# Will this change to a Trainium2 kernel pass its check?

The kernel runs 3 model parts in a row (ast, sdxl, stablelm) on the 8 cores of one Trainium2 chip. It is written with Tile and Bass and kept as a source tree under src/, which a build step joins into one file. The check builds it, runs it in the instruction-level simulator with the race detector on, and compares the outputs with a reference. The source before the change passes.

## The change

~~~diff
--- a/src/schedule.py
+++ b/src/schedule.py
@@ -10,7 +10,7 @@
 from src.sdxl.config import D as SDXL_D
 from src.stablelm import layer as stablelm_layer
 from src.stablelm.config import D as LM_D
-Y1_EARLY = 512
+Y1_EARLY = [(0, 512), (512, 1024)]
 def run(stack, tc, ins, outs):
     env = Env(tc, ins, outs)
     mem = env.mem = Arena(stack, tc, plan.buffers(), plan.stages(), plan.LATE)
@@ -44,16 +44,17 @@
         env.net.to_rows("y0", y0[:, :AST_D], arrival)
         env.net.store("y0", outs[0])
     def done(b):
-        if b == 0:
-            env.net.to_rows("y1", y1, c1=Y1_EARLY)
+        if b < len(Y1_EARLY):
+            env.net.to_rows("y1", y1, None, *Y1_EARLY[b])
     stats = sdxl.run(
         y0, stats, y1, at_queries=lambda: lm.scoped(lm.tables.build),
         next_layer=(lambda: lm.scoped(lm.load_first), at_gates, lambda: lm.scoped(lm.fold_first), lm.aside, done))
     def send_y1(arrival):
-        env.net.to_rows("y1", y1, arrival, Y1_EARLY, SDXL_D)
+        early = Y1_EARLY[-1][1]
+        env.net.to_rows("y1", y1, arrival, early, SDXL_D)
         def store():
-            env.net.store("y1", outs[1], arrival, c1=Y1_EARLY)
-            env.net.store("y1", outs[1], None, Y1_EARLY, SDXL_D)
+            env.net.store("y1", outs[1], arrival, 0, early)
+            env.net.store("y1", outs[1], None, early, SDXL_D)
         return store
     lm.run(y1, stats, send_y1)
 
~~~

## Review

The diff turns Y1_EARLY into two column ranges and calls env.net.to_rows for y1 from done(0) and done(1) instead of done(0) alone. Where are to_rows and store defined, and which lines of src/ call them or call done?

~~~text
$ grep -rnE 'to_rows|Y1_EARLY|\bdone\b|net\.store|def store|"y1"' src
src/sdxl/ffn.py:7:def run(env, x, stats, cols, row, out, loads, at_gates, waiting, aside, done):
src/sdxl/ffn.py:26:        done(b)
src/schedule.py:13:Y1_EARLY = 512
src/schedule.py:44:        env.net.to_rows("y0", y0[:, :AST_D], arrival)
src/schedule.py:45:        env.net.store("y0", outs[0])
src/schedule.py:46:    def done(b):
src/schedule.py:48:            env.net.to_rows("y1", y1, c1=Y1_EARLY)
src/schedule.py:51:        next_layer=(lambda: lm.scoped(lm.load_first), at_gates, lambda: lm.scoped(lm.fold_first), lm.aside, done))
src/schedule.py:53:        env.net.to_rows("y1", y1, arrival, Y1_EARLY, SDXL_D)
src/schedule.py:54:        def store():
src/schedule.py:55:            env.net.store("y1", outs[1], arrival, c1=Y1_EARLY)
src/schedule.py:56:            env.net.store("y1", outs[1], None, Y1_EARLY, SDXL_D)
src/common/section.py:18:        self.env, self.name, self.done = env, name, {}
src/common/section.py:27:        self.critical = self.env.tc.tile_critical(name=self.name, done=self.done)
src/common/section.py:35:                self.done.setdefault(key, []).extend(tiles)
src/common/section.py:36:            self.done.setdefault((steps.sem, steps.count), [])
src/common/spreadffn.py:19:    biases, done = [cols[key] for key in keys], []
src/common/spreadffn.py:24:                s.dve.wait(nc.tensor, done[n - DEPTH])
src/common/spreadffn.py:32:                s.dve.wait(nc.scalar, done[n - 3])
src/common/spreadffn.py:37:            done.append(s.dve.did(nc.vector.scalar_tensor_tensor(out, view(up), biases[1][:, m : m + 1], view(gelu), op0=ALU.add, op1=ALU.mult)))
src/common/stream.py:39:        with env.tc.tile_critical(name="stream", done={(sem, 16 * len(copies)): [slot[:]]}):
src/common/small.py:21:        with env.tc.tile_critical(name=self.name, done={(sem, 16 * len(self.loads)): [t[:] for t in self.tiles]}):
src/common/plan.py:15:RESULTS = {"y0": (768, 768), "y1": (768, 1280)}
src/common/exchange.py:26:    def to_rows(self, name, y, behind=None, c0=0, c1=None):
src/common/exchange.py:28:    def store(self, name, out, marker=None, c0=0, c1=None):
~~~

The grep places to_rows and store in src/common/exchange.py, at lines 26 and 28, and the call done(b) at src/sdxl/ffn.py line 26. What do to_rows and store do with behind, marker, c0 and c1, and what memory, queue and semaphore do they use?

~~~text
$ cat -n src/common/exchange.py | sed -n '1,60p'
1	from src.common.env import BF16, CORES, P
2	from src.common.order import after
3	GROUPS = [list(range(CORES))]
4	class Net:
5	    def __init__(self, env, stack, regions, results, exchanges):
6	        self.env = env
7	        self.tiles = {name: env.mem.tile(name, [P, size // 2], BF16) for name, size in regions.items()}
8	        self.results = {name: env.nc.dram_tensor(name, list(shape), BF16) for name, shape in results.items()}
9	        outs = [tile[:] for tile in self.tiles.values()] + [r[:, :] for r in self.results.values()]
10	        self.cc = stack.enter_context(env.tc.collective(replica_groups=GROUPS, shared_outs=outs, sems=exchanges))
11	        self.free = list(self.cc.sems)
12	    def region(self, name, n, at=0, rows=P):
13	        return self.tiles[name][:rows, at : at + n]
14	    def send(self, out, own, behind=None, **pattern):
15	        sem = self.free.pop(0)
16	        inc = self.cc.remote_dma_broadcast_einops(out, own, remote_sem=sem, **pattern)
17	        if behind is not None:
18	            after(self.env, self.cc.last_trigger, behind)
19	        return sem, inc, out
20	    def arrived(self, sem, inc, out):
21	        return self.cc.wait_inc(sem, inc, acquire=[out])
22	    def gather(self, out, own, pattern, behind=None, **sizes):
23	        return self.arrived(*self.send(out, own, behind, repeat=pattern, sizes=sizes or None))
24	    def scatter(self, out, own, pattern, behind=None, **sizes):
25	        return self.arrived(*self.send(out, own, behind, rearrange=pattern, sizes=sizes or None))
26	    def to_rows(self, name, y, behind=None, c0=0, c1=None):
27	        self.gather(self.results[name][:, c0:c1], y[:, c0:c1], "R p f -> S (R p) f", behind)
28	    def store(self, name, out, marker=None, c0=0, c1=None):
29	        dma = self.env.nc.sync.dma_start(out=out[:, c0:c1], in_=self.results[name][:, c0:c1], max_dma_last_dim=4096)
30	        if marker is not None:
31	            after(self.env, dma, marker)
~~~

The same grep shows done(b) called at src/sdxl/ffn.py line 26, inside run. In which order do the loop of b, the writes of the output y1 and the call of done stand, and which columns of the output are written before each call?

~~~text
$ cat -n src/sdxl/ffn.py | sed -n '1,50p'
1	from src.common import acttables, norm, spreadffn
2	from src.common.env import BF16, P
3	from src.common.norm import Stats
4	from src.common.warm import keep_warm
5	from src.sdxl.config import ARRIVAL, D, DOWN_BLOCKS, DOWN_CUTS, DOWN_PLACES, EPS, KT, MINE, UP_CUTS
6	PLACES = ("r2a", "r2b")
7	def run(env, x, stats, cols, row, out, loads, at_gates, waiting, aside, done):
8	    env.stream.narrow(env.mem.late_end)
9	    weights = [env.stream.load(env.ins["sdxl_w_" + n], UP_CUTS, chunk=D) for n in ("gate", "up")]
10	    w_down = env.stream.load(env.ins["sdxl_w_down"], DOWN_CUTS, run=1)
11	    loads()
12	    hT = env.mem.tile("hT", [P, 6, KT, 16], BF16)
13	    norm.to_features(env, x, D, stats, EPS, lambda: cols["g_m"], lambda: cols["b_m"], hT[:].rearrange("p i k t -> p k i t"), busy=10)
14	    acttables.use(env, acttables.GELU)
15	    landed, arrival = spreadffn.share(env, hT, KT, PLACES, spreadffn.THIRD)
16	    env.stream.hold_for(arrival)
17	    at_gates(arrival)
18	    waiting()
19	    keep_warm(env, ARRIVAL)
20	    hid = spreadffn.hidden(env, landed, PLACES, spreadffn.THIRD, KT, MINE // P, weights, cols, ("b_gate", "b_up"), aside)
21	    acttables.use(env, acttables.EXP)
22	    stats = Stats(env, out.shape[0])
23	    def extra(b):
24	        if b in again:
25	            stats.add(again[b])
26	        done(b)
27	    again = {0: out[:, :512], 1: out[:, 512:768]}
28	    spreadffn.down(env, x, row, hid, w_down, DOWN_BLOCKS, DOWN_PLACES, out, stats, extra)
29	    return stats
~~~

src/common/exchange.py lines 15 and 26-27 show that each to_rows pops one semaphore from a list filled from the argument exchanges, and src/sdxl/ffn.py lines 23-28 show done(b) called from extra, which is passed to spreadffn.down. Where is the number of exchanges set, where do further pops through gather, scatter and send stand, and where are DOWN_BLOCKS and DOWN_PLACES set?

~~~text
$ grep -rnE 'exchanges|EXCHANGES|Net\(|\.gather\(|\.scatter\(|\.send\(|\.arrived\(|to_rows\(|\.free\b|DOWN_BLOCKS|DOWN_PLACES|spreadffn\.share|\.share\(' src
src/sdxl/config.py:22:DOWN_BLOCKS = [(0, 512), (512, 1024), (1024, 1280)]
src/sdxl/config.py:23:DOWN_PLACES = ("r0a", "r0b", "r1a")
src/sdxl/memory.py:28:        self.arrival = self.env.net.gather(out.rearrange("p (r f) -> p r f", r=CORES), own[:], "R p f -> S p R f")
src/sdxl/ffn.py:5:from src.sdxl.config import ARRIVAL, D, DOWN_BLOCKS, DOWN_CUTS, DOWN_PLACES, EPS, KT, MINE, UP_CUTS
src/sdxl/ffn.py:15:    landed, arrival = spreadffn.share(env, hT, KT, PLACES, spreadffn.THIRD)
src/sdxl/ffn.py:28:    spreadffn.down(env, x, row, hid, w_down, DOWN_BLOCKS, DOWN_PLACES, out, stats, extra)
src/schedule.py:18:    env.net = Net(env, stack, plan.REGIONS, plan.RESULTS, plan.EXCHANGES)
src/schedule.py:44:        env.net.to_rows("y0", y0[:, :AST_D], arrival)
src/schedule.py:48:            env.net.to_rows("y1", y1, c1=Y1_EARLY)
src/schedule.py:53:        env.net.to_rows("y1", y1, arrival, Y1_EARLY, SDXL_D)
src/common/spreadffn.py:11:        arrival = env.net.gather(part, hT[:, i0:i1].rearrange("p i k t -> p (i k t)"), "R p f -> S p R f", arrival)
src/common/spreadffn.py:60:        env.net.scatter(got[b], part[:], "R (S j) i d -> S (i j) R d", j=16)
src/common/selfattention.py:17:    halves, arrival = spreadffn.share(env, hT, kt, HALVES, spreadffn.HALVES)
src/common/selfattention.py:34:        arrival = back.send(name, tile)
src/common/plan.py:16:EXCHANGES = 36
src/common/headsplit.py:44:        return self.env.net.scatter(self.landed[name], mixed[:], "R (S j) i d -> S (i j) R d", j=16)
src/common/exchange.py:5:    def __init__(self, env, stack, regions, results, exchanges):
src/common/exchange.py:10:        self.cc = stack.enter_context(env.tc.collective(replica_groups=GROUPS, shared_outs=outs, sems=exchanges))
src/common/exchange.py:11:        self.free = list(self.cc.sems)
src/common/exchange.py:15:        sem = self.free.pop(0)
src/common/exchange.py:23:        return self.arrived(*self.send(out, own, behind, repeat=pattern, sizes=sizes or None))
src/common/exchange.py:25:        return self.arrived(*self.send(out, own, behind, rearrange=pattern, sizes=sizes or None))
src/common/exchange.py:26:    def to_rows(self, name, y, behind=None, c0=0, c1=None):
src/common/exchange.py:27:        self.gather(self.results[name][:, c0:c1], y[:, c0:c1], "R p f -> S (R p) f", behind)
src/stablelm/enter.py:14:            arrivals.append(env.net.gather(half, zT[:, g * HALF : (g + 1) * HALF, :].rearrange("p k t -> p (k t)"), "R p f -> S p R f", arrivals[0] if g else None))
src/stablelm/enter.py:19:    env.net.scatter(slices, x[:], "R p (S c) -> S p R c", arrivals[1])
src/stablelm/attention.py:129:        env.net.gather(part, units.own[i][:].rearrange("p m t -> p (m t)"), "R p f -> S p R f")
src/stablelm/out.py:19:        env.net.gather(every, own[:n], "R p c -> S p R c")
~~~

src/sdxl/ffn.py line 28 passes extra, which calls done(b), into spreadffn.down; the first grep showed the file src/common/spreadffn.py with lines up to 37. At which point of each block b does down call extra, and which engine writes which columns of out before it?

~~~text
$ cat -n src/common/spreadffn.py | sed -n '1,75p'
1	from src.common.env import ACT, ALU, BF16, CORES, F32, P, TOK
2	from src.common.order import pipeline
3	from src.common.section import Section
4	HALVES, THIRD = ((0, 3), (3, 6)), ((0, 2), (2, 6))
5	TILES = CORES * TOK // P
6	DEPTH = 4
7	def share(env, hT, kt, places, parts):
8	    landed, arrival = [], None
9	    for place, (i0, i1) in zip(places, parts):
10	        part = env.net.region(place, CORES * kt * 16 * (i1 - i0)).rearrange("p (r f) -> p r f", r=CORES)
11	        arrival = env.net.gather(part, hT[:, i0:i1].rearrange("p i k t -> p (i k t)"), "R p f -> S p R f", arrival)
12	        landed.append(part.rearrange("p r (i k t) -> p k i r t", k=kt, t=16))
13	    return landed, arrival
14	def hidden(env, landed, places, parts, kt, tiles, weights, cols, keys, aside):
15	    nc, mem = env.nc, env.mem
16	    hid = mem.tile("hid", [P, tiles, TOK // 16, CORES, 16], BF16)
17	    banks = [[mem.bank([P, 512], F32) for _ in weights] for _ in range(DEPTH)]
18	    gelus = [mem.tile("gelu", [P, 512], F32) for _ in range(3)]
19	    biases, done = [cols[key] for key in keys], []
20	    with Section(env, "hidden", ("pe", "act", "dve")) as s:
21	        for n, (a, m) in enumerate((a, m) for a in range(2) for m in range(tiles)):
22	            (i0, i1), view = parts[a], lambda t: t[:, : P * (parts[a][1] - parts[a][0])].rearrange("p (i t) -> p i t", t=P)
23	            if n >= DEPTH:
24	                s.dve.wait(nc.tensor, done[n - DEPTH])
25	            for w, ps in zip(weights, banks[n % DEPTH]):
26	                for k in range(kt):
27	                    last = nc.tensor.matmul(view(ps), lhsT=w.at(k, m * P, (m + 1) * P), rhs=landed[a][:, k], start=k == 0, stop=k == kt - 1)
28	                s.pe.did(last)
29	            (gate, up), gelu = banks[n % DEPTH], gelus[n % 3]
30	            s.pe.wait(nc.scalar, 2 * n + 1)
31	            if n >= 3:
32	                s.dve.wait(nc.scalar, done[n - 3])
33	            gated = s.act.did(nc.scalar.activation(view(gelu), view(gate), ACT.Gelu_apprx_tanh, bias=biases[0][:, m : m + 1]))
34	            s.pe.wait(nc.vector, 2 * n + 2)
35	            s.act.wait(nc.vector, gated)
36	            out = hid[:, m, i0:i1].rearrange("p i s t -> p i (s t)")
37	            done.append(s.dve.did(nc.vector.scalar_tensor_tensor(out, view(up), biases[1][:, m : m + 1], view(gelu), op0=ALU.add, op1=ALU.mult)))
38	            aside(n, s)
39	        s.pe.release(*(env.net.tiles[place] for place in places), *(slot for w in weights for _, _, slot in w.pieces))
40	        s.dve.release(hid, cols.tile, *(ps for pair in banks for ps in pair), *gelus)
41	    return hid
42	def down(env, x, row, hid, w, blocks, places, out, stats, extra=None):
43	    nc, mem, tiles, got = env.nc, env.mem, hid.shape[1], {}
44	    def product(b):
45	        n0, n1 = blocks[b]
46	        part, banks = mem.tile("part", [P, TILES, n1 - n0], BF16), [mem.bank([P, n1 - n0], F32) for _ in range(TILES)]
47	        with Section(env, "down", ("pe", "act", "dve")) as s:
48	            for i, ps in enumerate(banks):
49	                for k in range(tiles):
50	                    last = nc.tensor.matmul(ps[:], lhsT=hid[:, k, i].rearrange("p s j -> p (s j)"), rhs=w.at(k, n0, n1), start=k == 0, stop=k == tiles - 1)
51	                s.pe.did(last)
52	                steps, engine = ((s.dve, nc.vector), (s.act, nc.scalar))[i % 2]
53	                s.pe.wait(engine, i + 1)
54	                steps.did(env.copy(part[:, i, :], ps[:], "act" if i % 2 else "dve"))
55	                steps.release(ps)
56	            s.act.release(part)
57	            s.dve.release(part)
58	            s.pe.release(hid, *(slot for _, _, slot in w.pieces))
59	        got[b] = env.net.region(places[b], CORES * (n1 - n0), rows=TOK).rearrange("p (r d) -> p r d", r=CORES)
60	        env.net.scatter(got[b], part[:], "R (S j) i d -> S (i j) R d", j=16)
61	    def total(b):
62	        n0, n1 = blocks[b]
63	        ps = mem.bank([TOK, n1 - n0], F32)
64	        row.add(ps[:], n0, n1)
65	        for r in range(CORES):
66	            nc.tensor.matmul(ps[:], lhsT=env.ident[:TOK, :TOK], rhs=got[b][:, r, :], start=False, stop=r == CORES - 1)
67	        nc.vector.tensor_tensor(out[:, n0:n1], ps[:], x[:, n0:n1], op=ALU.add)
68	        stats.add(out[:, n0:n1])
69	        if extra:
70	            extra(b)
71	    pipeline([(product, 0), (total, 2)], len(blocks))
~~~

src/common/spreadffn.py lines 67-70 write out[:, n0:n1] and call extra afterwards, and src/sdxl/config.py line 22 gives blocks 0 and 1 the ranges 0-512 and 512-1024, so each early send follows its writer. src/common/plan.py line 16 sets EXCHANGES to 36. Open hazards are semaphores running out, the send order behind the exchanges, and the store's cover. What does the plan say of regions and counts?

~~~text
$ cat -n src/common/plan.py | sed -n '1,60p'
1	from src.ast import plan as ast_plan
2	from src.common.env import P
3	from src.sdxl import plan as sdxl_plan
4	from src.stablelm import plan as stablelm_plan
5	SHARED = {
6	    "ident": (2 * P, 1), "eps": (64, 2), "ones": (2 * 3 * 96, 1), "one": (2, 1), "fuel": (2 * 512, 1), "stats": (6 * 4 * 5, 2), "mv": (8, 4), "rstd": (4, 4),
7	    "top": (32, 6), "sums": (32, 4), "inv": (32, 4),
8	}
9	UNTIL = {
10	    "queries": (2 * 10 * 2 * 96, 1, "sdxl.cross"), "pT": (2 * 6 * P, 3, "sdxl.attend"),
11	    "both": (12, 1, "sdxl.attend"), "mine": (8, 1, "sdxl.attend"), "units": (2 * 15 * P, 1, "sdxl.attend"),
12	}
13	REGIONS = {"r0a": 8192, "r0b": 8192, "r1a": 4096, "r2a": 5120, "r2b": 10240} | {"r1b": 4096, "r3a": 4096, "r3b": 2560, "r4": 1024}
14	LATE = "sdxl.gate_up"
15	RESULTS = {"y0": (768, 768), "y1": (768, 1280)}
16	EXCHANGES = 36
17	def stages():
18	    return ["setup", *ast_plan.STAGES, *sdxl_plan.STAGES, *stablelm_plan.STAGES]
19	def buffers():
20	    order = stages()
21	    out = {("", name): (size, copies, order[0], order[-1]) for name, (size, copies) in SHARED.items()}
22	    out |= {("", name): (size, copies, order[0], last) for name, (size, copies, last) in UNTIL.items()}
23	    out |= {("", name): (size, 1, order[0], order[-1]) for name, size in REGIONS.items()}
24	    return out | ast_plan.buffers() | sdxl_plan.buffers() | stablelm_plan.buffers()
~~~

src/schedule.py lines 44-56 hold the sends and stores of y0 and y1, and src/common/exchange.py line 15 takes one semaphore for each send. Which layers does src/schedule.py run, in which order, and what are arrival and at_gates there?

~~~text
$ cat -n src/schedule.py | sed -n '1,62p'
1	from src.ast import layer as ast_layer
2	from src.ast.config import D as AST_D
3	from src.common import acttables, consts, plan
4	from src.common.arena import Arena
5	from src.common.env import BF16, F32, SBUF_BYTES, TOK, Env
6	from src.common.exchange import Net
7	from src.common.small import Small
8	from src.common.stream import Stream
9	from src.sdxl import layer as sdxl_layer
10	from src.sdxl.config import D as SDXL_D
11	from src.stablelm import layer as stablelm_layer
12	from src.stablelm.config import D as LM_D
13	Y1_EARLY = 512
14	def run(stack, tc, ins, outs):
15	    env = Env(tc, ins, outs)
16	    mem = env.mem = Arena(stack, tc, plan.buffers(), plan.stages(), plan.LATE)
17	    env.stream = Stream(env, mem.early_end, SBUF_BYTES)
18	    env.net = Net(env, stack, plan.REGIONS, plan.RESULTS, plan.EXCHANGES)
19	    env.pid = env.nc.sync.partition_id()
20	    stack.enter_context(tc.manual_schedule())
21	    acttables.use(env, acttables.EXP)
22	    first, rest, others = Small(env, "small0"), Small(env, "small1"), Small(env, "small2")
23	    consts.build(env)
24	    x, stats = ast_layer.enter(env)
25	    vectors = ast_layer.Vectors(env, first, rest)
26	    sdxl, lm = sdxl_layer.Layer(env, others), stablelm_layer.Layer(env, others)
27	    asts = [ast_layer.Layer(env, i, vectors) for i in range(2)]
28	    env.stream.between = {1: rest} | {4 + i: group for i, group in enumerate(others.split(2))}
29	    lm.folded.clear()
30	    x, stats, weights = asts[0].attention(x, stats, waiting=lambda: consts.build_late(env))
31	    mem.scope = "ast0"
32	    x, stats = asts[0].ffn(x, stats, weights, mem.tile("x_end", [TOK, AST_D], F32))
33	    x, stats, weights = asts[1].attention(x, stats)
34	    lm.scoped(lm.tables.prepare)
35	    mem.scope = "ast"
36	    y0 = mem.tile("y0", [TOK, SDXL_D], BF16)
37	    for cols in (sdxl.cols, lm.cols):
38	        cols.get(next(iter(cols.at)))
39	    _, stats = asts[1].ffn(x, stats, weights, y0, again=(slice(0, 384), slice(384, 512)))
40	    mem.scope = "lm"
41	    y1 = mem.tile("x2", [TOK, LM_D], BF16)
42	    def at_gates(arrival):
43	        lm.scoped(lm.load_rest)
44	        env.net.to_rows("y0", y0[:, :AST_D], arrival)
45	        env.net.store("y0", outs[0])
46	    def done(b):
47	        if b == 0:
48	            env.net.to_rows("y1", y1, c1=Y1_EARLY)
49	    stats = sdxl.run(
50	        y0, stats, y1, at_queries=lambda: lm.scoped(lm.tables.build),
51	        next_layer=(lambda: lm.scoped(lm.load_first), at_gates, lambda: lm.scoped(lm.fold_first), lm.aside, done))
52	    def send_y1(arrival):
53	        env.net.to_rows("y1", y1, arrival, Y1_EARLY, SDXL_D)
54	        def store():
55	            env.net.store("y1", outs[1], arrival, c1=Y1_EARLY)
56	            env.net.store("y1", outs[1], None, Y1_EARLY, SDXL_D)
57	        return store
58	    lm.run(y1, stats, send_y1)
~~~

The grep of the pops shows gather, scatter and send inside spreadffn, selfattention, headsplit, sdxl/memory and stablelm files, each of which may run several times. Which lines call the functions that hold these pops, and over which loops, so that the sum can be set against 36?

~~~text
$ grep -rnE 'selfattention|headsplit|HeadSplit|spreadffn\.|memory\.|enter\.|out\.run|HALF\b|HALVES|\.land|landed|\bback\b|\bfor .* in .*(units|groups|parts|range\(2\)|blocks|GROUPS)|attention\.' src
src/sdxl/self_attention.py:1:from src.common import norm, selfattention
src/sdxl/self_attention.py:12:    x, stats = selfattention.run(
src/sdxl/config.py:1:from src.common.headsplit import Split
src/sdxl/layer.py:2:from src.common import selfattention
src/sdxl/layer.py:8:        ins, env.mem.scope, self.source = env.ins, "sdxl", memory.Memory(env)
src/sdxl/layer.py:16:        own = selfattention.load(env, SPLIT, KT, *(env.ins["sdxl_w_" + n] for n in "qkv"))
src/sdxl/layer.py:17:        x, stats, w_cq = self_attention.run(env, x, stats, own, self.source, cols, rows["b_o"], at_queries)
src/sdxl/layer.py:18:        x, stats = cross_attention.run(env, x, stats, w_cq, self.source, cols, rows["b_co"])
src/sdxl/ffn.py:15:    landed, arrival = spreadffn.share(env, hT, KT, PLACES, spreadffn.THIRD)
src/sdxl/ffn.py:20:    hid = spreadffn.hidden(env, landed, PLACES, spreadffn.THIRD, KT, MINE // P, weights, cols, ("b_gate", "b_up"), aside)
src/sdxl/ffn.py:28:    spreadffn.down(env, x, row, hid, w_down, DOWN_BLOCKS, DOWN_PLACES, out, stats, extra)
src/schedule.py:27:    asts = [ast_layer.Layer(env, i, vectors) for i in range(2)]
src/common/norm.py:32:    banks = [mem.bank([P, -(-kt // 2), t], BF16) for _ in range(2)]
src/common/spreadffn.py:4:HALVES, THIRD = ((0, 3), (3, 6)), ((0, 2), (2, 6))
src/common/spreadffn.py:8:    landed, arrival = [], None
src/common/spreadffn.py:9:    for place, (i0, i1) in zip(places, parts):
src/common/spreadffn.py:12:        landed.append(part.rearrange("p r (i k t) -> p k i r t", k=kt, t=16))
src/common/spreadffn.py:13:    return landed, arrival
src/common/spreadffn.py:14:def hidden(env, landed, places, parts, kt, tiles, weights, cols, keys, aside):
src/common/spreadffn.py:21:        for n, (a, m) in enumerate((a, m) for a in range(2) for m in range(tiles)):
src/common/spreadffn.py:27:                    last = nc.tensor.matmul(view(ps), lhsT=w.at(k, m * P, (m + 1) * P), rhs=landed[a][:, k], start=k == 0, stop=k == kt - 1)
src/common/stream.py:67:        widths = {name: sum(src.shape[1] for src in sources) for name, sources in parts.items()}
src/common/stream.py:69:        for name, sources in parts.items():
src/common/selfattention.py:4:from src.common.headsplit import HALVES, TILES, Back
src/common/selfattention.py:17:    halves, arrival = spreadffn.share(env, hT, kt, HALVES, spreadffn.HALVES)
src/common/selfattention.py:24:    heads = Projections(env, split, halves, [env.net.tiles[r] for r in HALVES], kt, own, bias)
src/common/selfattention.py:32:    back = Back(env, split)
src/common/selfattention.py:34:        arrival = back.send(name, tile)
src/common/selfattention.py:39:    attend.turn_full(env, back.landed["full"], mixT[:, :n], bias_v[0])
src/common/selfattention.py:40:    turn_rest = lambda: attend.turn_shared(env, back.landed["shared"], mixT[:, n:], bias_v[1])
src/common/consts.py:2:from src.common import headsplit
src/common/consts.py:18:    headsplit.build(env)
src/common/headsplit.py:4:HALF = TOK // 2
src/common/headsplit.py:6:HALVES = ("r0a", "r0b")
src/common/headsplit.py:39:        self.landed = {
src/common/headsplit.py:41:            "shared": env.net.region(SHARED, CORES * HEAD, rows=HALF).rearrange("t (r d) -> t r d", r=CORES),
src/common/headsplit.py:44:        return self.env.net.scatter(self.landed[name], mixed[:], "R (S j) i d -> S (i j) R d", j=16)
src/common/ownheads.py:2:from src.common.headsplit import THIRDS, TILES
src/common/ownheads.py:12:        self.flat = [mem.tile("flat", [P, THIRDS, kt, P], BF16) for _ in range(2)]
src/common/attend.py:2:from src.common.headsplit import HALF, TILES
(75 lines in all)
~~~

The plan gives 36 exchanges and schedule.py shows two AST layers, one SDXL run and one LM run; the previous grep was cut at 40 of 75 lines, so it does not give the whole list of loops. Which lines call the back sends, the share and down steps, the y0 or AST feed-forward exchange, and the loops over units and outputs that decide the sum?

~~~text
$ grep -rnE 'Back\(|back\.send|spreadffn|selfattention\.run|def send|for name, tile in|in enumerate\(units|def (exchange|gather|share|send|scatter|deliver|finish)|(OUT|DOWN|VOCAB|UNIT|PART|PIECE|CUT|GROUP)S? = |units\.own|net\.(region|tiles)|\.sems|PLACES =' src
src/sdxl/self_attention.py:12:    x, stats = selfattention.run(
src/sdxl/config.py:18:O_CUTS = [(0, 4, 0, D), (4, 8, 0, D), (8, 10, 0, D)]
src/sdxl/config.py:19:SQUARE_CUTS = [(0, KT, 0, D // 2), (0, KT, D // 2, D)]
src/sdxl/config.py:20:UP_CUTS = [(0, 5, 0, MINE), (5, 10, 0, MINE)]
src/sdxl/config.py:21:DOWN_CUTS = [(0, 3, 0, D), (3, 5, 0, D)]
src/sdxl/config.py:23:DOWN_PLACES = ("r0a", "r0b", "r1a")
src/sdxl/memory.py:27:        out = self.env.net.region(region, D)
src/sdxl/ffn.py:1:from src.common import acttables, norm, spreadffn
src/sdxl/ffn.py:6:PLACES = ("r2a", "r2b")
src/sdxl/ffn.py:15:    landed, arrival = spreadffn.share(env, hT, KT, PLACES, spreadffn.THIRD)
src/sdxl/ffn.py:20:    hid = spreadffn.hidden(env, landed, PLACES, spreadffn.THIRD, KT, MINE // P, weights, cols, ("b_gate", "b_up"), aside)
src/sdxl/ffn.py:28:    spreadffn.down(env, x, row, hid, w_down, DOWN_BLOCKS, DOWN_PLACES, out, stats, extra)
src/schedule.py:52:    def send_y1(arrival):
src/common/norm.py:15:    def finish(self, eps):
src/common/norm.py:38:    def finish(k, ps):
src/common/spreadffn.py:7:def share(env, hT, kt, places, parts):
src/common/spreadffn.py:10:        part = env.net.region(place, CORES * kt * 16 * (i1 - i0)).rearrange("p (r f) -> p r f", r=CORES)
src/common/spreadffn.py:39:        s.pe.release(*(env.net.tiles[place] for place in places), *(slot for w in weights for _, _, slot in w.pieces))
src/common/spreadffn.py:59:        got[b] = env.net.region(places[b], CORES * (n1 - n0), rows=TOK).rearrange("p (r d) -> p r d", r=CORES)
src/common/stream.py:14:    def finished(self, column):
src/common/stream.py:26:        self.sems = [env.tc.alloc_semaphore("stream%d" % i) for i in range(in_flight)]
src/common/stream.py:37:        env, sem = self.env, self.sems[self.count % len(self.sems)]
src/common/selfattention.py:2:from src.common import attend, residual, spreadffn
src/common/selfattention.py:17:    halves, arrival = spreadffn.share(env, hT, kt, HALVES, spreadffn.HALVES)
src/common/selfattention.py:24:    heads = Projections(env, split, halves, [env.net.tiles[r] for r in HALVES], kt, own, bias)
src/common/selfattention.py:32:    back = Back(env, split)
src/common/selfattention.py:33:    for name, tile in zip(("full", "shared"), mixed):
src/common/selfattention.py:34:        arrival = back.send(name, tile)
src/common/vectors.py:24:    def finish(self):
src/common/headsplit.py:8:UNITS = 15
src/common/headsplit.py:40:            "full": env.net.region(FULL, CORES * split.own, rows=TOK).rearrange("t (r d) -> t r d", r=CORES),
src/common/headsplit.py:41:            "shared": env.net.region(SHARED, CORES * HEAD, rows=HALF).rearrange("t (r d) -> t r d", r=CORES),
src/common/headsplit.py:43:    def send(self, name, mixed):
src/common/ownheads.py:94:    def finish(self, s):
src/common/exchange.py:3:GROUPS = [list(range(CORES))]
src/common/exchange.py:11:        self.free = list(self.cc.sems)
src/common/exchange.py:14:    def send(self, out, own, behind=None, **pattern):
src/common/exchange.py:22:    def gather(self, out, own, pattern, behind=None, **sizes):
src/common/exchange.py:24:    def scatter(self, out, own, pattern, behind=None, **sizes):
src/common/crossattend.py:3:GROUP = 4
(57 lines in all)
~~~

The grep of the pops placed one gather at src/stablelm/attention.py line 129, and the loop around it, not printed yet, decides how many semaphores the LM attention takes. Over which loop does that gather run, and how many turns has it?

~~~text
$ cat -n src/stablelm/attention.py | sed -n '88,150p'
88	                at, queries = (j, slice(HEAD * a, HEAD * a + HEAD)) if i == LAST else (a * (i + 1) + j, slice(0, n))
89	                last = nc.tensor.matmul(self.acc[:n, PAIRS * m + a, :], lhsT=pT[: k1 - k0, at, queries], rhs=self.v[: k1 - k0, j, m, HEAD * a : HEAD * a + HEAD], start=j == 0, stop=j == i)
90	        self.did("mixed", u, last, self.s.pe, self.acc, pT, self.v)
91	        if m == PAIRS - 1:
92	            self.leave(i, n, u)
93	    def leave(self, i, n, u):
94	        nc, sums, inv, mix = self.env.nc, self.sums[i], self.invs[i], self.mixes[i % 2]
95	        self.need(nc.vector, "weighed", u)
96	        if i == LAST:
97	            for a in range(2):
98	                last = nc.vector.reciprocal(inv[:HEAD, a::2], sums[HEAD * a : HEAD * (a + 1), :PAIRS])
99	        else:
100	            last = nc.vector.reciprocal(inv[:n], sums[:n])
101	        self.did("inverse", i, last, self.s.dve, sums, inv)
102	        self.need(nc.vector, "inverse", i)
103	        self.need(nc.vector, "mixed", u)
104	        self.need(nc.vector, "turned", i - 2)
105	        self.did("left", i, nc.vector.tensor_tensor(mix[:n], self.acc[:n], inv[:n].unsqueeze(2).to_broadcast([n, HEADS, HEAD]), op=ALU.mult), self.s.dve, self.acc, inv, mix)
106	    def turn(self, u):
107	        if u % PAIRS != PAIRS - 1:
108	            return
109	        nc, i = self.env.nc, u // PAIRS
110	        n, mix = TILES[i][1] - TILES[i][0], self.mixes[i % 2]
111	        back = self.back[:].bitcast(BF16)[:, : PAIRS * n].rearrange("p (m t) -> p m t", t=n)
112	        self.need(nc.tensor, "left", i)
113	        self.need(nc.tensor, "own", i - 1)
114	        for m in range(PAIRS):
115	            last = nc.tensor.transpose(back[:, m, :], mix[:n].rearrange("q h e -> q (h e)")[:, m::PAIRS], self.env.ident[:n, :n])
116	        self.did("turned", i, last, self.s.pe, self.back, mix)
117	        self.need(nc.scalar, "turned", i)
118	        self.did("own", i, nc.scalar.copy(self.own[i][:], back), self.s.act, self.back, self.own[i])
119	    def run(self):
120	        with Section(self.env, "lm_attend", ("pe", "act", "dve")) as self.s:
121	            pipeline([
122	                (self.score, 0), (self.flip, 2), (lambda u: self.empty(u, True), 2), (self.top, 0), (self.weigh, 0),
123	                (lambda u: self.empty(u, False), 2), (self.mix_in, 3), (self.turn, 4)], UNITS)
124	def run(env, qT, kT, v, tables, out):
125	    units, mixed = Units(env, qT, kT, v, tables), []
126	    units.run()
127	    for i, (n0, n1) in enumerate(TILES):
128	        part = env.net.region(("r0a", "r0b", "r1a")[i], CORES * PAIRS * (n1 - n0)).rearrange("p (r f) -> p r f", r=CORES)
129	        env.net.gather(part, units.own[i][:].rearrange("p m t -> p (m t)"), "R p f -> S p R f")
130	        mixed.append(part.rearrange("p r (m t) -> p r m t", t=n1 - n0))
131	    keep_warm(env, 4)
132	    for i in range(len(TILES)):
133	        out(i, mixed[i])
~~~

src/stablelm/attention.py lines 127-133 take one gather per entry of TILES, three regions being named, and call out once per entry; the cut list left memory, enter and out open. The pop grep placed one gather at src/stablelm/out.py line 19. How many turns does that gather have?

~~~text
$ cat -n src/stablelm/out.py | sed -n '1,60p'
1	from src.common.env import BF16, CORES, F32, P
2	from src.stablelm.config import D, MINE, OWN, PAIRS, TILES
3	class Output:
4	    def __init__(self, env, w_o, slices, tables):
5	        self.env, self.w_o, self.slices, self.tables = env, w_o, slices, tables
6	    def tile(self, i, mixed):
7	        env, nc, mem = self.env, self.env.nc, self.env.mem
8	        n0, n1 = TILES[i]
9	        n, ps = n1 - n0, mem.bank([P, MINE], F32, ring="lm_out")
10	        cores = range(n0 // OWN, (n1 - 1) // OWN + 1)
11	        for r in cores:
12	            at = P + n0 - OWN * r
13	            nc.tensor.matmul(ps[:n], lhsT=self.tables.pick[:, at : at + n], rhs=self.slices[:, r, :], start=r == cores[0], stop=False)
14	        for k in range(CORES * PAIRS):
15	            nc.tensor.matmul(ps[:n], lhsT=mixed[:, k // PAIRS, k % PAIRS, :], rhs=self.w_o.at(k, 0, MINE), start=False, stop=k == CORES * PAIRS - 1)
16	        own = mem.tile("y2_own", [P, MINE], BF16)
17	        nc.vector.tensor_copy(own[:n], ps[:n])
18	        every = env.net.region(("r2a", "r2b", "r3a")[i], D, rows=n).rearrange("p (r c) -> p r c", r=CORES)
19	        env.net.gather(every, own[:n], "R p c -> S p R c")
20	        nc.sync.dma_start(out=env.outs[2][n0:n1, :].rearrange("t (r c) -> t r c", r=CORES), in_=every)
~~~

src/stablelm/out.py lines 6-19 take one gather per call of tile, so the sum turns on memory, on the number of TILES and on whether other modules import share or down directly. The pop grep shows the memory gather at src/sdxl/memory.py line 28. Over how many regions or groups does memory send, how many TILES does the LM use, and does the AST import such steps?

~~~text
$ grep -rnE '"r[0-9][ab]?"|^ *TILES.*=|selfattention\.run|spreadffn import|[^.a-z_](share|down)\(|^def total|GROUPS? in|source\.(send|share|load|keys|run|build|gather)|\.Memory\(|class Memory|for g in|for region|def pipeline|def after|REGIONS? =' src
src/sdxl/self_attention.py:10:        source.load()
src/sdxl/self_attention.py:12:    x, stats = selfattention.run(
src/sdxl/config.py:23:DOWN_PLACES = ("r0a", "r0b", "r1a")
src/sdxl/layer.py:8:        ins, env.mem.scope, self.source = env.ins, "sdxl", memory.Memory(env)
src/sdxl/memory.py:5:class Memory:
src/sdxl/memory.py:14:        self.keys, self.values = (self.product(n, region) for n, region in (("k", "r3a"), ("v", "r3b")))
src/sdxl/ffn.py:6:PLACES = ("r2a", "r2b")
src/common/spreadffn.py:5:TILES = CORES * TOK // P
src/common/spreadffn.py:7:def share(env, hT, kt, places, parts):
src/common/spreadffn.py:42:def down(env, x, row, hid, w, blocks, places, out, stats, extra=None):
src/common/order.py:4:def after(env, later, earlier):
src/common/order.py:7:def pipeline(steps, count, ticks=None):
src/common/plan.py:13:REGIONS = {"r0a": 8192, "r0b": 8192, "r1a": 4096, "r2a": 5120, "r2b": 10240} | {"r1b": 4096, "r3a": 4096, "r3b": 2560, "r4": 1024}
src/common/headsplit.py:3:TILES = CORES * TOK // P
src/common/headsplit.py:6:HALVES = ("r0a", "r0b")
src/common/headsplit.py:7:FULL, SHARED = "r1b", "r4"
src/ast/attention.py:13:    x, stats = selfattention.run(
src/ast/ffn.py:6:TILES = HIDDEN // P
src/ast/ffn.py:28:        for g in range(1, len(ups)):
src/build.py:122:            mine -= {g for x in ast.walk(n) if isinstance(x, ast.Global) for g in x.names}
src/build.py:133:            mine = {x.id for g in n.generators for x in ast.walk(g.target) if isinstance(x, ast.Name)}
src/stablelm/config.py:15:TILES = [(0, 128), (128, 256), (256, 320)]
src/stablelm/enter.py:13:            half = env.net.region(("r2a", "r2b")[g], CORES * HALF * OWN).rearrange("p (r f) -> p r f", r=CORES)
src/stablelm/enter.py:18:    slices = env.net.region("r1b", D, rows=TOK).rearrange("p (r c) -> p r c", r=CORES)
src/stablelm/attention.py:128:        part = env.net.region(("r0a", "r0b", "r1a")[i], CORES * PAIRS * (n1 - n0)).rearrange("p (r f) -> p r f", r=CORES)
src/stablelm/qkv.py:28:            self.did("product", u, last, self.s.pe, self.acc[u], self.w, *(self.env.net.tiles[r] for r in ("r2a", "r2b")))
src/stablelm/out.py:18:        every = env.net.region(("r2a", "r2b", "r3a")[i], D, rows=n).rearrange("p (r c) -> p r c", r=CORES)
~~~

Memory takes two exchanges, the LM has three TILES, and no direct import of share or down was printed; src/ast/ffn.py appears in no line of the pop list. The sum is therefore 32 against 36. The lines of after, pipeline and wait_inc were not opened, so queue order and DRAM tracking stay open at low weight. Does the changed kernel pass the check?

## Verdict

1. The change sends y1 columns 512-1024 from done(1) in a third exchange; the late send shrinks to 1024-1280, and the first store covers 0-1024.
2. Source data: DOWN_BLOCKS (src/sdxl/config.py line 22) has block 1 as 512-1024. src/common/spreadffn.py lines 67-70 write that range on the vector engine before extra(1), and src/sdxl/ffn.py line 26 then calls done(1). No unwritten column is named; blocks and ranges agree.
3. Semaphores: src/common/exchange.py line 15 pops one for each send from 36 (src/common/plan.py line 16), without return. The sum is y0 1, y1 3, self-attention 3 runs of 2 shares and 2 back sends (12), memory 2, SDXL feed-forward 2 and 3 (5), LM enter 2 and 1 (3), LM attention 3, LM out 3: 32. The list does not run out, and each semaphore serves one send, so no other increment meets its wait.
4. Destination: results y1 is 1280 columns wide; the three ranges are disjoint, and the two stores cut at 1024.
5. Open: the store of 0-1024 must wait for two arrivals. Each acquires its own slice (exchange.py line 21), so Tile likely orders both; the library was not read.
6. Open: the new wait likely stands after the scatter of block 2 and before the LM exchanges, in the same order on each core, so a cycle is unlikely. The weightiest risk, the count, is closed.

Forecast: passes.

## The check

~~~text
tile_stack_ast_sdxl_stablelm.py: 45 modules, 1755 lines
Relative error of output 0 in the simulator: 3.851e-03
Relative error of output 1 in the simulator: 4.680e-03
Relative error of output 2 in the simulator: 4.831e-03
1 passed
~~~

## What the pass rests on

The check passed with all three outputs below 5e-3; why it passed is not shown by that. The strongest guard read so far is that src/common/spreadffn.py line 67 writes block b before extra(b) at line 70 sends that range. Which lines of the library report a read of unwritten bytes, and would a send of unwritten columns meet them?

~~~text
$ grep -rnE 'potentially conflicting|uninitialized|[Uu]nwritten|never written|without.*written' lib/concourse
(library or docs, not printed)
~~~

The pipeline in src/common/spreadffn.py line 71 runs total two steps behind product. Its definition was printed at src/common/order.py line 7, but its body was not read. In which order do product and total of blocks 0, 1 and 2 run, and what does after add?

~~~text
$ grep -rnE . src/common/order.py
1:from concourse import bass, mybir
2:def bare(instruction):
3:    return instruction.ins if isinstance(instruction, bass.BassInstruction) else instruction
4:def after(env, later, earlier):
5:    info = mybir.DependencyInfo(mybir.DependencyClass.Sync, mybir.DependencyReason.DATA)
6:    env.tc.add_manual_dep(bare(later), bare(earlier).name, info, reason="order")
7:def pipeline(steps, count, ticks=None):
8:    for tick in ticks or range(count + max(delay for _, delay in steps)):
9:        for step, delay in steps:
10:            if 0 <= tick - delay < count:
11:                step(tick - delay)
~~~

bass_interp_rust.pyi lines 453-465 state a check of reads, on by default, that raises where a read finds unwritten bytes or another tensor's and is switched off where a run does not put its values to the test, and src/common/order.py lines 7-11 run total(0) one tick ahead of total(1). Does lib/concourse/tile.py refuse a read of tile bytes that no earlier instruction wrote, which would end the build before the simulator's check?

~~~text
$ grep -rnE 'before (it is|being|any|it was|its first)? ?(writ|wrote)|no writer|not been written|read.before.write|not (yet )?written|no prior write|without a write' lib/concourse/tile.py
(nothing)
~~~

The pattern matched nothing in lib/concourse/tile.py, so no refusal in those words was seen there; a refusal elsewhere is not excluded. src/common/order.py lines 8-11 put total(0) in tick 2 and total(1) in tick 3. What does the check report when done(0) sends all 1024 columns, with the writer of 512-1024 still a tick ahead?

Each early range is sent at the done(b) of the block that wrote it: src/common/spreadffn.py line 67 writes out[:, n0:n1] and line 70 calls extra(b). One range, 0-1024, sent at done(0) keeps the late send and the stores whole, but the send stands in the program ahead of the write of 512-1024 in total(1). The send then has no earlier write of those columns to follow, so it should read columns of y1 that are unwritten or hold another tensor's bytes.

~~~diff
--- a/src/schedule.py
+++ b/src/schedule.py
@@ -10,7 +10,7 @@
 from src.sdxl.config import D as SDXL_D
 from src.stablelm import layer as stablelm_layer
 from src.stablelm.config import D as LM_D
-Y1_EARLY = [(0, 512), (512, 1024)]
+Y1_EARLY = [(0, 1024)]
 def run(stack, tc, ins, outs):
     env = Env(tc, ins, outs)
     mem = env.mem = Arena(stack, tc, plan.buffers(), plan.stages(), plan.LATE)
~~~

The build likely passes, and the simulator should stop at the early send of y1 with uninitialized or potentially conflicting bytes in columns 512-1024 of the tile x2.

~~~text
tile_stack_ast_sdxl_stablelm.py: 45 modules, 1755 lines
E   concourse.bass_interp.WorkerFailure: Worker process crashed during simulation: 2 (exit code 1), 3 (exit code 1), 4 (exit code 1), 6 (exit code 1)
E   Worker 2 raised RuntimeError: Attempt to read data for sbuf tensor x2_1937 (id: 138) accessed memory that's potentially conflicting with
E     - gelu_3465 (debug: Some(OpDebugInfo(OpDebugInfoData { op_name: None, tensorizer_id: None, filename: Some("tile_stack_ast_sdxl_stablelm.py"), lineno: Some(147), bass_funcname: Some("common_arena__Arena.tile"), kernel_name: Some("test_tile_stack_ast_sdxl_stablelm:timed_kernel"), 
E    [len(self.mem_ids) = 288]
E   caused by RuntimeError: in instruction I-3985: OpDebugInfo(OpDebugInfoData { op_name: None, tensorizer_id: None, filename: Some("tile_stack_ast_sdxl_stablelm.py"), lineno: Some(182), bass_funcname: Some("common_exchange__Net.send"), kernel_name: Some("test_tile_stack_ast_sdxl_stablelm:timed_kernel"), 
E   (The other workers' errors are in this exception's `raised`, and on stderr.)
1 failed
~~~

## Why

In the changed kernel each early send of y1 (tile x2) follows its writer: src/common/spreadffn.py line 67 writes block b's columns on the vector engine, line 70 calls extra(b), and for blocks 0 and 1 done(b) in src/schedule.py sends that same range. That version passed. With one range, 0-1024, sent at done(0), the simulator stopped at an instruction of Net.send: its read of x2 met bytes potentially conflicting with a gelu tile. The message as printed names no columns; in program order the write of 512-1024 stands in total(1), one tick after that send. The runs do not isolate the semaphore supply, nor what orders the first y1 store behind both early arrivals. In these runs, early y1 sends placed after the writes of all their columns held, and one placed ahead of part of them failed.

Read before the verdict: src/common/exchange.py:1-60, src/sdxl/ffn.py:1-50, src/common/spreadffn.py:1-75, src/common/plan.py:1-60, src/schedule.py:1-62, src/stablelm/attention.py:88-150, src/stablelm/out.py:1-60.
